# Will this change to a Trainium2 kernel pass its check?

The kernel runs 3 model parts in a row (starcoder3, gmlpb, pe) on the 8 cores of one Trainium2 chip. It is written with Tile and Bass and kept as a source tree under src/, which a build step joins into one file. The check builds it, runs it in the instruction-level simulator with the race detector on, and compares the outputs with a reference. The source before the change passes.

## The change

~~~diff
--- a/src/common/arena.py
+++ b/src/common/arena.py
@@ -1,7 +1,7 @@
 SIZES = {
     "w_q": 9216, "w_kv": 12288, "w_dn": 36864, "x": 6144, "x_own": 3072, "xr": 3840, "bo": 768, "w_up": 36864, "h": 24576, "h4": 6144,
     "mix_": 6144, "h2_": 6144, "w_o": 18432, "q": 3840, "k": 1280, "kv_own": 512, "kv_all": 4096, "kv": 2048, "kv4": 512,
-    "part0": 5120, "recv": 8192, "hid_own": 7680, "res": 7680, "part1": 5120, "x2rows": 6144, "rt_raw": 640, "rt_wide": 1280, "b_dn": 768,
+    "part0": 5120, "recv": 8192, "hid_own": 7680, "res": 7680, "part1": 5120, "x2rows": 6144, "cos_raw": 640, "cos_wide": 1280, "sin_raw": 640, "sin_wide": 1280, "b_dn": 768,
     "g_in": 24576, "g_out": 12288, "side": 4096, "gx": 1024, "gh": 512, "gate": 3072, "raw": 1024, "gated": 3072, "gt": 1536,
     "g_s": 3072, "b_s": 3072, "b_out": 1024, "b_in": 1024, "xb": 2048, "gy": 2048, "pos_rows": 1024, "pos_turn": 1024, "pos": 512,
     "pos_s": 512, "b_pos": 32, "gst": 32,
@@ -20,9 +20,9 @@
 END = I + 6144
 PLACES = (
     stack(A, "w_q0", "w_q1", "w_kv") | stack(A, "w_dn")
-    | stack(B, "x0", "x1", "x2", "x3", "x_own", "rt_raw", "rt_wide") | stack(B, "w_up") | stack(B, "p_qkv", "p_fold", "p_o", "p_up", "hp")
+    | stack(B, "x0", "x1", "x2", "x3", "x_own", "cos_raw", "cos_wide", "sin_raw", "sin_wide") | stack(B, "w_up") | stack(B, "p_qkv", "p_fold", "p_o", "p_up", "hp")
     | stack(C, "h", "h4") | stack(C, "h2_0", "h2_1", "h2_2", "h2_3", "h2_4")
-    | stack(C, "gh", "gate", "raw0", "raw1", "raw2", "gt", "g_s0", "b_s0", "g_s1", "b_s1", "b_out0", "b_out1", "b_in0", "b_in1", "xb", "gy0", "pos0", "pos1", "pos_s")
+    | stack(C, "g_s0", "b_s0", "b_out0", "b_in0", "pos0", "gh", "pos_s", "gt", "pos1") | stack(C + 12288, "gate", "raw0", "raw1", "raw2", "xb", "gy0", "g_s1", "b_s1", "b_out1", "b_in1")
     | stack(C, "px", "ph_own", "pqk", "pv", "p_mix", "p_xb", "p_xn", "p_h2own", "p_y", "p_ls_a", "p_b_o", "p_ls_m", "p_b_down", "p_hid")
     | stack(D, "mix_0", "mix_1", "mix_2", "mix_3", "mix_4", "w_o") | stack(D, "g_in", "g_out", "side0", "side1", "side2")
     | stack(D, "p_h2", "p_recv") | stack(D + 24576, "p_dn") | stack(D + 36864, "p_x2", "p_xd")
@@ -30,7 +30,8 @@
     | stack(G, "hid_own") | stack(H, "res") | stack(H, "part1", "gst0", "gst1", "b_pos0", "b_pos1", "pos_rows0") | stack(I, "x2rows")
 )
 SAME = {"x4": "mix_4", "gated": "gate", "pos_rows1": "pos_rows0", "pos_turn": "gt", "gx": "gt", "gy1": "gy0", "p_part": "p_qkv",
-        "mixg0": "raw0", "mixg1": "raw1", "p_low": "p_xb", "p_raw": "p_xn", "p_t": "p_xn"}
+        "mixg0": "raw0", "mixg1": "raw1", "p_low": "p_xb", "p_raw": "p_xn", "p_t": "p_xn",
+        "p_cos_raw": "cos_raw", "p_cos_wide": "cos_wide", "p_sin_raw": "sin_raw", "p_sin_wide": "sin_wide"}
 class Arena:
     def __init__(self, cx, pool):
         self.cx, self.pool = cx, pool
--- a/src/common/linear.py
+++ b/src/common/linear.py
@@ -1,5 +1,6 @@
 def accumulate(cx, out, pairs, start=True, stop=True):
     last = len(pairs) - 1
     for i, (lhsT, rhs) in enumerate(pairs):
-        cx.nc.tensor.matmul(out, lhsT, rhs, start=start and i == 0, stop=stop and i == last)
+        ins = cx.nc.tensor.matmul(out, lhsT, rhs, start=start and i == 0, stop=stop and i == last)
+    return ins
 
--- a/src/common/rope.py
+++ b/src/common/rope.py
@@ -10,13 +10,16 @@
     kept = work.tile(shape, BF16, name="rope_k", tag="rope_k", bufs=1)
     cx.nc.vector.tensor_tensor(kept[:], q, cos, op=ALU.mult)
     cx.nc.vector.tensor_tensor(out, kept[:], turned[:], op=ALU.add)
-def table(cx, arena, psum, src, tiles, copies, store):
+def load(cx, arena, name, src, tiles, copies, queue):
     nc, n = cx.nc, src.shape[1]
-    raw = arena.tile("rt_raw", [128, tiles, n], BF16)
-    nc.scalar.dma_start(out=raw[:], in_=src.rearrange("(t p) n -> p t n", p=128))
-    wide = arena.tile("rt_wide", [128, tiles, 128], BF16)
+    raw = arena.tile(f"{name}_raw", [128, tiles, n], BF16)
+    queue.dma_start(out=raw[:], in_=src.rearrange("(t p) n -> p t n", p=128))
+    wide = arena.tile(f"{name}_wide", [128, tiles, 128], BF16)
     for view, sign in copies(wide):
         nc.gpsimd.tensor_scalar(view, raw[:], float(sign), None, op0=ALU.mult)
+    return wide
+def table(cx, psum, wide, tiles, store):
+    nc = cx.nc
     for t in range(tiles):
         ps = psum.tile([128, 128], BF16, name="rt_ps", tag="tp")
         nc.tensor.transpose(ps[:], wide[:, t, :], cx.t["eye"][:])
--- a/src/common/stream.py
+++ b/src/common/stream.py
@@ -7,13 +7,12 @@
     def load(self, tile, pairs, after=None, queue=None):
         tc, queue = self.cx.tc, queue or self.cx.nc.sync
         sem, self.turn = self.sems[self.turn % RING], self.turn + 1
-        with tc.tile_critical(name=f"load{self.turn}", done={(sem, 16 * len(pairs)): [tile]}):
+        with tc.tile_critical(name=f"load{self.turn}", done={(sem, 16 * len(pairs)): [tile]}) as section:
             for out, src in pairs:
-                ins = queue.dma_start(out=out, in_=src)
-                ins.then_inc(sem, 16)
-                if after is not None:
-                    dep = mybir.DependencyInfo(mybir.DependencyClass.Sync, mybir.DependencyReason.DATA)
-                    tc.add_manual_dep(ins.ins, after.ins.name, dep, reason="held back")
+                queue.dma_start(out=out, in_=src).then_inc(sem, 16)
+        if after is not None:
+            dep = mybir.DependencyInfo(mybir.DependencyClass.Sync, mybir.DependencyReason.DATA)
+            tc.add_manual_dep(section, after.ins.name, dep, reason="held back")
 def cut(tile, src, pieces):
     step = src.shape[1] // pieces
     return [(tile[:, i : i + step, :], src[:, i : i + step, :]) for i in range(0, src.shape[1], step)]
--- a/src/gmlpb/flow.py
+++ b/src/gmlpb/flow.py
@@ -8,14 +8,9 @@
     vec["pos"] = position.flipped(cx, arena, psum, rows, b)
     position.bias(cx, work, rows, b_pos, vec["b_s"])
     return vec
-def prepare_all(cx, arena, work, psum):
-    return [prepare(cx, arena, work, psum, b) for b in range(c.BLOCKS)]
-def run(cx, arena, work, psum, tail, vecs, x):
+def run(cx, arena, work, psum, tail, b, x, vec, w):
     table, at = tail
-    for b in range(c.BLOCKS):
-        w_in, w_out = weights.load(cx, arena, b)
-        x = block(cx, arena, work, psum, b, x, vecs[b], w_in, w_out, table, at[f"{c.L}g_a{b}"], at[f"{c.L}b_a{b}"])
-    return x
+    return block(cx, arena, work, psum, b, x, vec, *w, table, at[f"{c.L}g_a{b}"], at[f"{c.L}b_a{b}"])
 def block(cx, arena, work, psum, b, x, vec, w_in, w_out, table, gain, bias):
     nc = cx.nc
     h = expand.enter(cx, arena, work, psum, x, table, gain, bias)
--- a/src/gmlpb/position.py
+++ b/src/gmlpb/position.py
@@ -5,9 +5,9 @@
     rows = arena.tile(f"pos_rows{b}", [c.TOK, c.T], BF16)
     b_pos = arena.tile(f"b_pos{b}", [c.TOK, 1], BF16)
     for t in range(c.TILES):
-        mine, at = slice(t * c.SHARE, (t + 1) * c.SHARE), bass.ds(cx.rank * c.SHARE + t * P, c.SHARE)
-        cx.nc.sync.dma_start(out=rows[mine], in_=cx.ins[f"{c.L}w_pos{b}"][at, :])
-        cx.nc.sync.dma_start(out=b_pos[mine], in_=cx.ins[f"{c.L}b_pos{b}"][at, :], allow_slow_non_contiguous=True)
+        mine, at = slice(t * c.SHARE, (t + 1) * c.SHARE), bass.ds(cx.rank_on(cx.nc.gpsimd) * c.SHARE + t * P, c.SHARE)
+        cx.nc.gpsimd.dma_start(out=rows[mine], in_=cx.ins[f"{c.L}w_pos{b}"][at, :])
+        cx.nc.gpsimd.dma_start(out=b_pos[mine], in_=cx.ins[f"{c.L}b_pos{b}"][at, :], allow_slow_non_contiguous=True)
     return rows, b_pos
 def flipped(cx, arena, psum, rows, b):
     turn = arena.tile("pos_turn", [c.TOK, c.KEYS, P], BF16)
--- a/src/pe/flow.py
+++ b/src/pe/flow.py
@@ -6,10 +6,11 @@
 def tables(cx, arena, keep, psum):
     pairs = lambda w: [w[:].rearrange("p t (h i two) -> p t h i two", h=c.HEADS, two=2)[:, :, h, :, k] for h in range(c.HEADS) for k in range(2)]
     for n, signs in (("cos", (1, 1, 1, 1)), ("sin", (-1, 1, -1, 1))):
+        wide = rope.load(cx, arena, f"p_{n}", cx.ins[c.L + n], c.TILES, lambda w: zip(pairs(w), signs), cx.nc.gpsimd)
         out = cx.t[f"p_{n}"] = keep.tile([P, c.T], BF16, name=f"p_{n}")
         seen = out[:].rearrange("p (r t q) -> p t r q", r=CORES, t=c.TILES)
         store = lambda t, ps: cx.nc.scalar.copy(seen[:, t], ps[:].rearrange("p (r q) -> p r q", r=CORES))
-        rope.table(cx, arena, psum, cx.ins[c.L + n], c.TILES, lambda w: zip(pairs(w), signs), store)
+        rope.table(cx, psum, wide, c.TILES, store)
 def run(cx, arena, work, psum, tail, y):
     table, at = tail
     y = y[: c.TOK]
--- a/src/schedule.py
+++ b/src/schedule.py
@@ -5,6 +5,7 @@
 from src.common.vectors import ColumnTable
 from src.gmlpb import config as gc
 from src.gmlpb import flow as gflow
+from src.gmlpb import weights as gweights
 from src.pe import config as pc
 from src.pe import flow as pflow
 from src.starcoder3 import config as sc
@@ -28,16 +29,23 @@
     consts.identity(cx, keep)
     s = sflow.Flow(cx, arena, keep, work, psum)
     star = [sc.L + n for n in ("b_a", "g_a", "b_q", "b_k", "b_v", "g_m", "b_m", "b_up")]
-    s.begin(lambda: column_table(cx, keep, psum, "star", cx.nc.scalar, star))
+    s.begin(lambda: column_table(cx, keep, psum, "star", cx.nc.gpsimd, star))
     s.first_half()
     consts.row_picks(cx, keep, gc.FF // gc.WIDE, gc.TOK)
     names = [gc.L + n + str(b) for b in range(gc.BLOCKS) for n in ("g_a", "b_a")] + [pc.L + n for n in ("g_a", "b_a", "b_q", "b_k", "b_v", "g_m", "b_m", "b_up")]
-    s.second_half()
-    tail = column_table(cx, keep, psum, "tail", cx.nc.sync, names)
+    tail = column_table(cx, keep, psum, "tail", cx.nc.gpsimd, names)
+    w, vec = {}, {}
+    def loads(b):
+        w[b] = gweights.load(cx, arena, b)
+    def prepare(b):
+        vec[b] = gflow.prepare(cx, arena, work, psum, b)
+    s.second_half(lambda: loads(0), lambda: prepare(0))
     s.behind()
-    prepared = gflow.prepare_all(cx, arena, work, psum)
     cx.fill(5)
-    y = gflow.run(cx, arena, work, psum, tail, prepared, s.edge())
+    x = gflow.run(cx, arena, work, psum, tail, 0, s.edge(), vec[0], w[0])
+    loads(1)
+    prepare(1)
+    y = gflow.run(cx, arena, work, psum, tail, 1, x, vec[1], w[1])
     pflow.tables(cx, arena, keep, psum)
     y2 = pflow.run(cx, arena, work, psum, tail, y)
     s.store(y, y2)
--- a/src/starcoder3/flow.py
+++ b/src/starcoder3/flow.py
@@ -20,13 +20,16 @@
         for t in (2, 3, 4):
             self.x[t] = ln_in.load(cx, arena, t)
         self.st = ln_in.own_stats(cx, self.work, self.own)
+    def rope_loads(self):
+        cx = self.cx
+        halves = lambda w: (w[:, :, : c.HD // 2], w[:, :, c.HD // 2 :])
+        load = lambda n, signs: rope.load(cx, self.arena, n, cx.ins[c.L + n], c.TILES, lambda w: zip(halves(w), signs), cx.nc.scalar)
+        self.wide = {"cos": load("cos", (1, 1)), "sin": load("sin", (-1, 1))}
     def rope_tables(self):
         cx = self.cx
-        halves = lambda w: (w[:, :, : c.HD // 2], w[:, :, c.HD // 2 :])
-        for n, signs in (("cos", (1, 1)), ("sin", (-1, 1))):
+        for n, wide in self.wide.items():
             out = cx.t[n] = self.keep.tile([P, c.T], BF16, name=f"s_{n}")
-            store = lambda t, ps: cx.nc.scalar.copy(out[:, c.cols(t)], ps[:])
-            rope.table(cx, self.arena, self.psum, cx.ins[c.L + n], c.TILES, lambda w: zip(halves(w), signs), store)
+            rope.table(cx, self.psum, wide, c.TILES, lambda t, ps: cx.nc.scalar.copy(out[:, c.cols(t)], ps[:]))
     def norm_in(self, t):
         i = slice(t, t + 1)
         ln_in.scale(self.cx, self.x[t], self.rstd[:, i], self.shift[:, i], on_act=t in (1, 3))
@@ -54,6 +57,8 @@
         self.mixes = [arena.tile(f"mix_{t}", [P, CORES, c.HEADS, P], BF16) for t in range(c.TILES)]
         with phase(cx, "main", [every_x[:], every[:]] + [m[:] for m in self.mixes[: c.MAIN]], 3 + c.MAIN) as link:
             ln_in.share(link, every_x, self.st)
+            consts.rest(cx, self.keep)
+            self.rope_loads()
             self.bias, fold_bias = fold.biases(cx, self.keep, psum, self.table, self.at)
             for i in range(c.HEADS):
                 fold_bias(i)
@@ -63,7 +68,6 @@
             self.norm_in(0)
             self.norm_in(1)
             self.flips(0)
-            consts.rest(cx, self.keep)
             self.all_queries(0)
             self.norm_in(2)
             self.rope_tables()
@@ -114,7 +118,7 @@
             send = lambda t=t, own=own: link.gather(self.mixes[t][:], own[:], "R p j n -> S p R j n")
             units += [attention.Unit(self.cx, self.work, self.psum, t, j, own, self.bias[:, 4:5], send if j == c.HEADS - 1 else None) for j in range(c.HEADS)]
         attention.run(self.cx, units, idle)
-    def second_half(self):
+    def second_half(self, loads, prepare):
         cx, arena = self.cx, self.arena
         self.b_dn = self.keep.tile([P, c.COLS], BF16, name="b_dn")
         spread(cx, self.b_dn[:], cx.ins[c.L + "b_down"], P, cx.nc.gpsimd)
@@ -134,13 +138,15 @@
             self.norm_mid(1, link)
             self.project(3, link)
             self.norm_mid(2, link)
-            weights.down(cx, arena)
-            self.up(0, [0, 1, 2])
+            gate = self.up(0, [0, 1, 2])
+            weights.down(cx, arena, gate)
             self.norm_mid(3, link)
             self.up(0, [3, 4, 5])
             self.project(4, link)
+            loads()
             self.up(1)
             self.norm_mid(4, link)
+            prepare()
             for t in (2, 3):
                 self.down(t - 2, 0, part[:, t - 2, :])
                 self.up(t)
@@ -160,7 +166,8 @@
         link.deal(self.x2rows[c.rows(t)], xb[:], "R (S q) n -> S q R n")
     def up(self, t, chunks=range(c.FCHUNKS)):
         for f in chunks:
-            mlp.up(self.cx, self.psum, t, self.h2[t], f, self.col("b_up", f))
+            last = mlp.up(self.cx, self.psum, t, self.h2[t], f, self.col("b_up", f))
+        return last
     def down(self, t, b, out):
         mlp.down(self.cx, self.psum, t, b, out)
     def edge(self):
--- a/src/starcoder3/mlp.py
+++ b/src/starcoder3/mlp.py
@@ -4,8 +4,9 @@
 def up(cx, psum, t, h, f, bias):
     ps = psum.tile([P, P], F32, name="up_ps", tag="mm")
     w = cx.t["w_up"]
-    linear.accumulate(cx, ps[:], [(w[:, r * c.PARTS + i, c.cols(f)], h[:, r, i, :]) for r in range(CORES) for i in range(c.PARTS)])
+    last = linear.accumulate(cx, ps[:], [(w[:, r * c.PARTS + i, c.cols(f)], h[:, r, i, :]) for r in range(CORES) for i in range(c.PARTS)])
     cx.nc.scalar.activation(cx.t["hid_own"][:, f, c.cols(t)], ps[:], ACT.Gelu_apprx_tanh, bias=bias, scale=1.0)
+    return last
 def down(cx, psum, t, b, out):
     ps = psum.tile([P, c.BLOCK], F32, name="dn_ps", tag="mm")
     block = slice(b * c.BLOCK, (b + 1) * c.BLOCK)
~~~

## Review

The diff re-places many tiles in src/common/arena.py and gives gate, raw and xb a new stack at C + 12288. This look reads that file whole: where do A to I start, how does stack lay out bytes, and does Arena guard two tiles that share bytes?

~~~text
$ cat -n src/common/arena.py | sed -n '1,75p'
1	SIZES = {
2	    "w_q": 9216, "w_kv": 12288, "w_dn": 36864, "x": 6144, "x_own": 3072, "xr": 3840, "bo": 768, "w_up": 36864, "h": 24576, "h4": 6144,
3	    "mix_": 6144, "h2_": 6144, "w_o": 18432, "q": 3840, "k": 1280, "kv_own": 512, "kv_all": 4096, "kv": 2048, "kv4": 512,
4	    "part0": 5120, "recv": 8192, "hid_own": 7680, "res": 7680, "part1": 5120, "x2rows": 6144, "rt_raw": 640, "rt_wide": 1280, "b_dn": 768,
5	    "g_in": 24576, "g_out": 12288, "side": 4096, "gx": 1024, "gh": 512, "gate": 3072, "raw": 1024, "gated": 3072, "gt": 1536,
6	    "g_s": 3072, "b_s": 3072, "b_out": 1024, "b_in": 1024, "xb": 2048, "gy": 2048, "pos_rows": 1024, "pos_turn": 1024, "pos": 512,
7	    "pos_s": 512, "b_pos": 32, "gst": 32,
8	    "p_qkv": 6144, "p_fold": 3072, "p_o": 16384, "p_up": 8192, "p_dn": 8192, "hp": 3072, "p_m": 768, "p_h2": 6144, "p_recv": 16384,
9	    "px": 1024, "ph_own": 384, "pqk": 1536, "pv": 768, "p_mix": 768, "p_xb": 4096, "p_x2": 4096, "p_xn": 2048, "p_h2own": 768,
10	    "p_hid": 3072, "p_part": 6144, "p_xd": 4096, "p_y": 2048, "p_ls_a": 2048, "p_b_o": 2048, "p_ls_m": 2048, "p_b_down": 2048,
11	}
12	def size(name):
13	    return SIZES[name] if name in SIZES else SIZES[name.rstrip("0123456789")]
14	def stack(at, *names):
15	    out = {}
16	    for n in names:
17	        out[n], at = at, at + -(-size(n) // 32) * 32
18	    return out
19	A, B, C, D, F, G, H, I = 0, 36864, 73728, 104448, 153600, 167936, 175616, 183296
20	END = I + 6144
21	PLACES = (
22	    stack(A, "w_q0", "w_q1", "w_kv") | stack(A, "w_dn")
23	    | stack(B, "x0", "x1", "x2", "x3", "x_own", "rt_raw", "rt_wide") | stack(B, "w_up") | stack(B, "p_qkv", "p_fold", "p_o", "p_up", "hp")
24	    | stack(C, "h", "h4") | stack(C, "h2_0", "h2_1", "h2_2", "h2_3", "h2_4")
25	    | stack(C, "gh", "gate", "raw0", "raw1", "raw2", "gt", "g_s0", "b_s0", "g_s1", "b_s1", "b_out0", "b_out1", "b_in0", "b_in1", "xb", "gy0", "pos0", "pos1", "pos_s")
26	    | stack(C, "px", "ph_own", "pqk", "pv", "p_mix", "p_xb", "p_xn", "p_h2own", "p_y", "p_ls_a", "p_b_o", "p_ls_m", "p_b_down", "p_hid")
27	    | stack(D, "mix_0", "mix_1", "mix_2", "mix_3", "mix_4", "w_o") | stack(D, "g_in", "g_out", "side0", "side1", "side2")
28	    | stack(D, "p_h2", "p_recv") | stack(D + 24576, "p_dn") | stack(D + 36864, "p_x2", "p_xd")
29	    | stack(F, "q", "k", "kv_own", "kv_all", "kv", "kv4") | stack(F, "part0", "recv", "p_m") | stack(G, "xr", "bo")
30	    | stack(G, "hid_own") | stack(H, "res") | stack(H, "part1", "gst0", "gst1", "b_pos0", "b_pos1", "pos_rows0") | stack(I, "x2rows")
31	)
32	SAME = {"x4": "mix_4", "gated": "gate", "pos_rows1": "pos_rows0", "pos_turn": "gt", "gx": "gt", "gy1": "gy0", "p_part": "p_qkv",
33	        "mixg0": "raw0", "mixg1": "raw1", "p_low": "p_xb", "p_raw": "p_xn", "p_t": "p_xn"}
34	class Arena:
35	    def __init__(self, cx, pool):
36	        self.cx, self.pool = cx, pool
37	    def tile(self, name, shape, dtype, sub=0):
38	        t = self.pool.tile(shape, dtype, name=name, offset=PLACES[SAME.get(name, name)] + sub)
39	        self.cx.t[name] = t
40	        return t
~~~

C is 73728 and D 104448. In the new stacks g_s0 to pos1 end at C + 11776, within h2_0 and h2_1 (2 x 6144), and b_in1 ends at C + 30720 = D. pos_rows0 lies at H + 5248 and res covers H to H + 7680. From the hunks in src/starcoder3/flow.py: who still uses h2, res, mix and w_o where loads and prepare now run?

~~~text
$ cat -n src/starcoder3/flow.py | sed -n '44,123p'
44	    def rotate(self, t):
45	        qkv.rotate_queries(self.cx, self.work, self.psum, t, self.raw)
46	    def first_half(self):
47	        cx, arena, work, psum = self.cx, self.arena, self.work, self.psum
48	        arena.tile("h", [P, c.CHUNKS, c.MAIN * P], BF16)
49	        arena.tile("h4", [P, c.CHUNKS, P], BF16)
50	        arena.tile("q", [P, c.HEADS, c.T], BF16)
51	        arena.tile("k", [P, c.TILES, P], BF16)
52	        every_x = self.keep.tile([P, c.MAIN, 2, 3 * 6], F32, name="every_x")
53	        every = arena.tile("kv_all", [P, CORES, 2, P], BF16)
54	        self.mixes = [arena.tile(f"mix_{t}", [P, CORES, c.HEADS, P], BF16) for t in range(c.TILES)]
55	        with phase(cx, "main", [every_x[:], every[:]] + [m[:] for m in self.mixes[: c.MAIN]], 3 + c.MAIN) as link:
56	            ln_in.share(link, every_x, self.st)
57	            self.bias, fold_bias = fold.biases(cx, self.keep, psum, self.table, self.at)
58	            for i in range(c.HEADS):
59	                fold_bias(i)
60	            for i in range(2):
61	                fold.gains(cx, cx.t[f"w_q{i}"], self.table, self.at["g_a"] + 12 * i)
62	            self.rstd, self.shift = ln_in.finish(cx, work, every_x)
63	            self.norm_in(0)
64	            self.norm_in(1)
65	            self.flips(0)
66	            consts.rest(cx, self.keep)
67	            self.all_queries(0)
68	            self.norm_in(2)
69	            self.rope_tables()
70	            self.flips(1)
71	            self.rotate(0)
72	            self.all_queries(1)
73	            self.norm_in(3)
74	            self.flips(2)
75	            self.rotate(1)
76	            for i in range(c.HEADS, c.HEADS + 2):
77	                fold_bias(i)
78	            fold.gains(cx, cx.t["w_kv"], self.table, self.at["g_a"])
79	            oproj.residual(cx, arena)
80	            weights.out(cx, arena)
81	            self.flips(3)
82	            self.all_queries(2)
83	            own, h = arena.tile("kv_own", [P, 2, P], BF16), qkv.own_tile(cx)
84	            qkv.key(cx, psum, h, own, self.bias[:, 3:4])
85	            qkv.value(cx, psum, h, own)
86	            link.gather(every[:], own[:], "R p a b -> S p R a b")
87	            self.rotate(2)
88	            weights.up(cx, arena)
89	            ln_in.scale_alone(cx, work, self.x[4])
90	            self.all_queries(3)
91	            self.last_tile()
92	            cx.fill(1.6)
93	            self.rotate(3)
94	            qkv.gathered(cx, arena, every)
95	            for t in range(c.MAIN):
96	                qkv.rotate_key(cx, work, psum, t)
97	            self.attend(range(c.MAIN), link, 0.7)
98	            cx.filler.drain()
99	    def last_tile(self):
100	        cx, t = self.cx, c.MAIN
101	        add, own = cx.filler.add, self.arena.tile("kv4", [P, 2, P], BF16)
102	        h = lambda k: cx.t["h4"][:, k, :]
103	        add(1.6, lambda: self.flips(t))
104	        add(1.6, lambda: qkv.key(cx, self.psum, h, own, self.bias[:, 3:4]))
105	        add(1.6, lambda: qkv.value(cx, self.psum, h, own))
106	        for j in range(c.HEADS):
107	            add(1.6, lambda j=j: self.queries(t, j))
108	        add(0.3, lambda: qkv.rotate_key(cx, self.work, self.psum, t))
109	        add(0.3, lambda: self.rotate(t))
110	    def attend(self, tiles, link, idle):
111	        units = []
112	        for t in tiles:
113	            own = self.work.tile([P, c.HEADS, P], BF16, name="mix_own", tag="mix_own")
114	            send = lambda t=t, own=own: link.gather(self.mixes[t][:], own[:], "R p j n -> S p R j n")
115	            units += [attention.Unit(self.cx, self.work, self.psum, t, j, own, self.bias[:, 4:5], send if j == c.HEADS - 1 else None) for j in range(c.HEADS)]
116	        attention.run(self.cx, units, idle)
117	    def second_half(self):
118	        cx, arena = self.cx, self.arena
119	        self.b_dn = self.keep.tile([P, c.COLS], BF16, name="b_dn")
120	        spread(cx, self.b_dn[:], cx.ins[c.L + "b_down"], P, cx.nc.gpsimd)
121	        self.stats = [self.keep.tile([P, CORES, 6], F32, name=f"sts{t}") for t in range(c.TILES)]
122	        self.h2 = [arena.tile(f"h2_{t}", [P, CORES, c.PARTS, P], BF16) for t in range(c.TILES)]
123	        self.x2rows = arena.tile("x2rows", [c.ROWS, CORES, c.COLS], BF16)
~~~

The first file gave the layout, and the rest of src/starcoder3/flow.py holds the second half, where the diff inserts loads() and prepare(). This look asks which tiles the lines after those two insertions still read or write, and how each phase closes.

~~~text
$ cat -n src/starcoder3/flow.py | sed -n '117,196p'
117	    def second_half(self):
118	        cx, arena = self.cx, self.arena
119	        self.b_dn = self.keep.tile([P, c.COLS], BF16, name="b_dn")
120	        spread(cx, self.b_dn[:], cx.ins[c.L + "b_down"], P, cx.nc.gpsimd)
121	        self.stats = [self.keep.tile([P, CORES, 6], F32, name=f"sts{t}") for t in range(c.TILES)]
122	        self.h2 = [arena.tile(f"h2_{t}", [P, CORES, c.PARTS, P], BF16) for t in range(c.TILES)]
123	        self.x2rows = arena.tile("x2rows", [c.ROWS, CORES, c.COLS], BF16)
124	        self.recv = arena.tile("recv", [c.ROWS, CORES, c.BLOCK], BF16)
125	        arena.tile("hid_own", [P, c.FCHUNKS, c.T], BF16)
126	        outs = [v[:] for t in range(c.TILES) for v in (self.stats[t], self.h2[t])] + [self.x2rows[:], self.mixes[4][:], self.recv[: c.MAIN_ROWS]]
127	        part = arena.tile("part0", [P, c.TILES, c.BLOCK], BF16)
128	        with phase(cx, "main", outs, 3 * c.TILES + 2) as link:
129	            self.project(0, link)
130	            self.project(1, link)
131	            self.attend([4], link, 0)
132	            self.norm_mid(0, link)
133	            self.project(2, link)
134	            self.norm_mid(1, link)
135	            self.project(3, link)
136	            self.norm_mid(2, link)
137	            weights.down(cx, arena)
138	            self.up(0, [0, 1, 2])
139	            self.norm_mid(3, link)
140	            self.up(0, [3, 4, 5])
141	            self.project(4, link)
142	            self.up(1)
143	            self.norm_mid(4, link)
144	            for t in (2, 3):
145	                self.down(t - 2, 0, part[:, t - 2, :])
146	                self.up(t)
147	            for t in (2, 3):
148	                self.down(t, 0, part[:, t, :])
149	            link.deal(self.recv[: c.MAIN_ROWS], part[:, : c.MAIN, :], "R (S q) t n -> S (t q) R n")
150	        self.flat = self.x2rows[:].rearrange("p r n -> p (r n)")
151	    def project(self, t, link):
152	        own = self.work.tile([P, 1, 6], F32, name="st_own", tag="st_own")
153	        oproj.tile(self.cx, self.psum, t, self.mixes[t], own)
154	        link.gather(self.stats[t][:], own[:, 0, :], "R p s -> S p R s")
155	    def norm_mid(self, t, link):
156	        cx = self.cx
157	        h = ln_mid.tile(cx, self.work, self.psum, t, self.stats[t][:], self.table, self.at["g_m"], self.at["b_m"])
158	        link.gather(self.h2[t][:], h[:], "R p a n -> S p R a n")
159	        xb = oproj.row_share(cx, self.work, t, self.b_dn)
160	        link.deal(self.x2rows[c.rows(t)], xb[:], "R (S q) n -> S q R n")
161	    def up(self, t, chunks=range(c.FCHUNKS)):
162	        for f in chunks:
163	            mlp.up(self.cx, self.psum, t, self.h2[t], f, self.col("b_up", f))
164	    def down(self, t, b, out):
165	        mlp.down(self.cx, self.psum, t, b, out)
166	    def edge(self):
167	        x = self.flat[:, : c.BLOCK]
168	        mlp.total(self.cx, self.psum, self.recv, x, slice(0, c.MAIN_ROWS))
169	        return x[: c.MAIN_ROWS]
170	    def behind(self):
171	        add, cx = self.cx.filler.add, self.cx
172	        self.part, self.dealt = {}, []
173	        for f in range(c.FCHUNKS):
174	            add(1.6, lambda f=f: self.up(4, [f]))
175	        for b in range(c.BLOCKS):
176	            tiles = [4] if b == 0 else list(range(c.TILES))
177	            add(0, lambda b=b: self.open_block(b))
178	            for i, t in enumerate(tiles):
179	                add(1.6, lambda b=b, i=i, t=t: self.down(t, b, self.part[b][:, i, :]))
180	            add(0, lambda b=b: self.deal_block(b), talks=True)
181	    def open_block(self, b):
182	        self.part[b] = self.arena.tile(f"part{(b + 1) % 2}", [P, c.TILES, c.BLOCK], BF16)
183	    def deal_block(self, b):
184	        cx, part = self.cx, self.part[b]
185	        every = cx.nc.dram_tensor(f"recv{b}", [c.SHARE if b == 0 else c.ROWS, CORES, c.BLOCK], BF16)
186	        with phase(cx, "main", [every[:, :, :]], 1) as link:
187	            if b == 0:
188	                link.deal(every[:, :, :], part[:, 0, :], "R (S q) n -> S q R n")
189	            else:
190	                link.deal(every[:, :, :], part[:], "R (S q) t n -> S (t q) R n")
191	        self.dealt.append((b, every))
192	        if len(self.dealt) > 1:
193	            self.finish_block()
194	    def finish_block(self):
195	        b, src = self.dealt.pop(0)
196	        rows = slice(c.MAIN_ROWS if b == 0 else 0, c.ROWS)
~~~

After prepare, the open phase still holds up(2), up(3), down and a deal; h2_0 and h2_1 are read earlier, yet h2_0, h2_1 and mixes[4] (D + 24576, shared with g_out) stay outputs of the open phase. Open: does phase guard its outputs at its close, and which counts, rank_on and manual dependencies does src define?

~~~text
$ grep -rnE 'def (phase|gather|deal|rank_on|load|cut|fill|drain|add|setup|close|spread|column_table|begin|rest|row_picks)|rank_on|tile_critical|add_manual_dep|class |phase\(' src
src/starcoder3/flow.py:7:class Flow:
src/starcoder3/flow.py:12:    def begin(self, table):
src/starcoder3/flow.py:55:        with phase(cx, "main", [every_x[:], every[:]] + [m[:] for m in self.mixes[: c.MAIN]], 3 + c.MAIN) as link:
src/starcoder3/flow.py:128:        with phase(cx, "main", outs, 3 * c.TILES + 2) as link:
src/starcoder3/flow.py:183:    def deal_block(self, b):
src/starcoder3/flow.py:186:        with phase(cx, "main", [every[:, :, :]], 1) as link:
src/starcoder3/flow.py:206:        with phase(cx, "main", [d[:, :, :] for d in dram], 3) as link:
src/starcoder3/ln_in.py:8:def load_own(cx, arena):
src/starcoder3/ln_in.py:15:            pairs.append((own[at : at + c.SHARE, :], cx.ins[c.L + "x"][bass.ds(cx.rank_on(queue) * c.SHARE + t * P, c.SHARE), h * HALF : (h + 1) * HALF]))
src/starcoder3/ln_in.py:18:def load(cx, arena, t):
src/starcoder3/attention.py:4:class Unit:
src/starcoder3/weights.py:6:def load(cx, arena, tile, shape, name, pieces, after=None):
src/starcoder3/qkv.py:26:    at = (cx.rank_on(cx.nc.tensor) % c.GROUP) * P
src/starcoder3/qkv.py:28:def gathered(cx, arena, every):
src/starcoder3/qkv.py:30:    at = (cx.rank_on(cx.nc.vector) // c.GROUP) * c.GROUP
src/pe/flow.py:21:    with phase(cx, "main", [h[:]], 1) as link:
src/pe/flow.py:32:    with phase(cx, "main", [m[:]], 1) as link:
src/pe/flow.py:38:    with phase(cx, "main", [h[:]], 1) as link:
src/pe/flow.py:48:    with phase(cx, "main", [every[:]], 2) as link:
src/pe/weights.py:28:def rest(cx, arena):
src/schedule.py:17:class Psum:
src/schedule.py:22:def column_table(cx, keep, psum, name, queue, names):
src/common/base.py:13:class Ctx:
src/common/base.py:17:        self.rank = self.rank_on(tc.nc.sync)
src/common/base.py:21:    def rank_on(self, engine):
src/common/arena.py:34:class Arena:
src/common/stream.py:3:class Stream:
src/common/stream.py:7:    def load(self, tile, pairs, after=None, queue=None):
src/common/stream.py:10:        with tc.tile_critical(name=f"load{self.turn}", done={(sem, 16 * len(pairs)): [tile]}):
src/common/stream.py:16:                    tc.add_manual_dep(ins.ins, after.ins.name, dep, reason="held back")
src/common/stream.py:17:def cut(tile, src, pieces):
src/common/consts.py:3:def fill_where(nc, out, pattern, compare, fill, base=0, rows=1):
src/common/consts.py:10:def row_picks(cx, pool, k, n):
src/common/consts.py:36:def rest(cx, pool):
src/common/vectors.py:2:class ColumnTable:
src/common/vectors.py:7:    def add(self, src, queue):
src/common/vectors.py:19:def spread(cx, out, src, rows, queue=None):
src/common/fill.py:1:class Filler:
src/common/fill.py:4:    def add(self, cost, fn, talks=False):
src/common/fill.py:6:    def fill(self, us):
(51 lines in all)
~~~

Those lines show the phase uses but not its definition, so whether it guards its outputs at its close is still open, and src/common/base.py:21 defines rank_on. This look asks how src/common puts semaphores, links, rank and table loads together, and which queue each load takes.

~~~text
$ grep -rnE '[a-z]' src/common/base.py
1:from concourse import mybir
2:from src.common.fill import Filler
3:from src.common.stream import Stream
4:BF16 = mybir.dt.bfloat16
5:F32 = mybir.dt.float32
6:I32 = mybir.dt.int32
7:ACT = mybir.ActivationFunctionType
8:ALU = mybir.AluOpType
9:AXIS = mybir.AxisListType
12:CHIP = [list(range(CORES))]
13:class Ctx:
14:    def __init__(self, tc, ins, outs):
15:        self.tc, self.nc, self.ins, self.outs = tc, tc.nc, ins, outs
16:        self.ranks = {}
17:        self.rank = self.rank_on(tc.nc.sync)
18:        self.t, self.turn, self.filler = {}, 0, Filler()
19:        self.fill = self.filler.fill
20:        self.stream = Stream(self)
21:    def rank_on(self, engine):
22:        if engine.engine not in self.ranks:
23:            self.ranks[engine.engine] = engine.partition_id()
24:        return self.ranks[engine.engine]
~~~

The listing of src/common/base.py shows rank_on but no phase. The gmlpb block starts moved: this look asks how its weights, position, expand and mixing code open arena tiles, phases and queues, so that loads(0), prepare(0), loads(1) and prepare(1) can be placed in time.

~~~text
$ grep -rnE 'arena\.tile|def |link\.|Link|[pP]hase|\.load\(|dma_start|PLACES|import|filler|fill\(|psum\.tile' src/gmlpb
src/gmlpb/expand.py:1:from src.common import evac, flip, linear, norm
src/gmlpb/expand.py:2:from src.common.base import ACT, BF16, F32, P
src/gmlpb/expand.py:3:from src.gmlpb import config as c
src/gmlpb/expand.py:4:def enter(cx, arena, work, psum, x, table, gain, bias):
src/gmlpb/expand.py:5:    xn = arena.tile("gx", [c.TOK, c.D], BF16)
src/gmlpb/expand.py:7:    cx.fill(3)
src/gmlpb/expand.py:9:    h = arena.tile("gh", [P, c.CHUNKS, c.TOK], BF16)
src/gmlpb/expand.py:13:def block(cx, psum, h, w_in, b_in, n, out):
src/gmlpb/expand.py:14:    ps = psum.tile([c.TOK, c.WIDE], F32, name="in_ps", tag="mm")
src/gmlpb/side.py:1:from src.common import linear, norm
src/gmlpb/side.py:2:from src.common.base import ALU, BF16, F32, P
src/gmlpb/side.py:3:from src.gmlpb import config as c
src/gmlpb/side.py:4:def statistics(cx, work, sides):
src/gmlpb/side.py:13:def scaled(cx, arena, work, pos, every):
src/gmlpb/side.py:15:    out = arena.tile("pos_s", [P, c.KEYS, c.TOK], BF16)
src/gmlpb/side.py:21:def center(cx, work, psum, pos_s, means):
src/gmlpb/side.py:22:    ps = psum.tile([c.TOK, 2], F32, name="cen_ps", tag="tp")
src/gmlpb/side.py:29:def mix(cx, arena, psum, n, pos_s, side, center, gain, bias, out):
src/gmlpb/side.py:30:    ps = psum.tile([c.TOK, c.WIDE], F32, name="mixg_ps", tag="mm")
src/gmlpb/side.py:32:    t = arena.tile(f"mixg{n % 2}", [c.TOK, c.WIDE], BF16)
src/gmlpb/contract.py:1:from src.common import evac, flip, linear
src/gmlpb/contract.py:2:from src.common.base import ALU, BF16, F32, P
src/gmlpb/contract.py:3:from src.gmlpb import config as c
src/gmlpb/contract.py:4:def flips(cx, arena, psum, gated):
src/gmlpb/contract.py:5:    return arena.tile("gt", [P, c.HALF // P, c.TOK], BF16)
src/gmlpb/contract.py:6:def turn(cx, psum, gated, gt, n):
src/gmlpb/contract.py:10:def out(cx, psum, gt, w_out, x, y):
src/gmlpb/contract.py:11:    ps = psum.tile([c.TOK, c.D], F32, name="outg_ps", tag="mm")
src/gmlpb/config.py:1:from src.common.base import CORES, P
src/gmlpb/config.py:13:def block(n):
src/gmlpb/flow.py:1:from src.common.base import ALU, BF16, CORES, F32, P
src/gmlpb/flow.py:2:from src.common.exchange import phase
src/gmlpb/flow.py:3:from src.gmlpb import config as c
src/gmlpb/flow.py:4:from src.gmlpb import contract, expand, position, side, weights
src/gmlpb/flow.py:5:def prepare(cx, arena, work, psum, b):
src/gmlpb/flow.py:7:    rows, b_pos = position.load(cx, arena, b)
src/gmlpb/flow.py:11:def prepare_all(cx, arena, work, psum):
src/gmlpb/flow.py:13:def run(cx, arena, work, psum, tail, vecs, x):
src/gmlpb/flow.py:16:        w_in, w_out = weights.load(cx, arena, b)
src/gmlpb/flow.py:19:def block(cx, arena, work, psum, b, x, vec, w_in, w_out, table, gain, bias):
(77 lines in all)
~~~

The grep showed phase imported from src/common/exchange.py; pos_turn and gx are tiles at gt. src/gmlpb/flow.py names the vectors and the exchange of a block, so this look asks: which tiles does prepare write, and which tile do peers write while prepare(1) runs?

~~~text
$ cat -n src/gmlpb/flow.py | sed -n '1,70p'
1	from src.common.base import ALU, BF16, CORES, F32, P
2	from src.common.exchange import phase
3	from src.gmlpb import config as c
4	from src.gmlpb import contract, expand, position, side, weights
5	def prepare(cx, arena, work, psum, b):
6	    vec = weights.vectors(cx, arena, b)
7	    rows, b_pos = position.load(cx, arena, b)
8	    vec["pos"] = position.flipped(cx, arena, psum, rows, b)
9	    position.bias(cx, work, rows, b_pos, vec["b_s"])
10	    return vec
11	def prepare_all(cx, arena, work, psum):
12	    return [prepare(cx, arena, work, psum, b) for b in range(c.BLOCKS)]
13	def run(cx, arena, work, psum, tail, vecs, x):
14	    table, at = tail
15	    for b in range(c.BLOCKS):
16	        w_in, w_out = weights.load(cx, arena, b)
17	        x = block(cx, arena, work, psum, b, x, vecs[b], w_in, w_out, table, at[f"{c.L}g_a{b}"], at[f"{c.L}b_a{b}"])
18	    return x
19	def block(cx, arena, work, psum, b, x, vec, w_in, w_out, table, gain, bias):
20	    nc = cx.nc
21	    h = expand.enter(cx, arena, work, psum, x, table, gain, bias)
22	    sides = [arena.tile(f"side{n}", [P, c.KEYS, c.WIDE], BF16) for n in range(c.SIDES)]
23	    raws = [arena.tile(f"raw{n}", [c.TOK, c.WIDE], BF16) for n in range(c.SIDES)]
24	    stats = arena.tile(f"gst{b}", [P, c.KEYS, 2], F32)
25	    with phase(cx, "main", [s[:] for s in sides] + [stats[:]], c.SIDES + 1) as link:
26	        for n in range(c.SIDES):
27	            expand.block(cx, psum, h, w_in, vec["b_in"], c.SIDES + n, raws[n][:])
28	            link.gather(sides[n][:], raws[n][:], "R t f -> S (R t f)", strict=False)
29	        own = side.statistics(cx, work, [r[:] for r in raws])
30	        link.gather(stats[:], own[:], "R t s -> S (R t s)", strict=False)
31	    gate = arena.tile("gate", [c.TOK, c.HALF], BF16)
32	    for n in range(c.SIDES):
33	        cols = c.block(n)
34	        expand.block(cx, psum, h, w_in, vec["b_in"], n, gate[:, cols])
35	        nc.vector.tensor_tensor(vec["g_s"][:, cols], vec["g_s"][:, cols], gate[:, cols], op=ALU.mult)
36	        nc.vector.tensor_tensor(vec["b_s"][:, cols], vec["b_s"][:, cols], gate[:, cols], op=ALU.mult)
37	    xb = arena.tile("xb", [c.TOK, c.D], F32)
38	    nc.gpsimd.tensor_tensor(xb[:], x, vec["b_out"][:], op=ALU.add)
39	    cx.fill(5)
40	    pos_s, means = side.scaled(cx, arena, work, vec["pos"], stats[:])
41	    center = side.center(cx, work, psum, pos_s, means)
42	    gated = arena.tile("gated", [c.TOK, c.HALF], BF16)
43	    gt = arena.tile("gt", [P, c.HALF // P, c.TOK], BF16)
44	    for n in range(c.SIDES):
45	        side.mix(cx, arena, psum, n, pos_s, sides[n], center, vec["g_s"], vec["b_s"], gated)
46	        contract.turn(cx, psum, gated, gt, n)
47	    y = arena.tile(f"gy{b}", [c.TOK, c.D], F32 if b == 0 else BF16)
48	    contract.out(cx, psum, gt, w_out, xb[:], y[:])
49	    return y[:]
~~~

The import at src/gmlpb/flow.py:2 points to src/common/exchange.py. This look asks how a phase signals its peers that its outputs may be written, how its counts are set, which engine waits, and whether gpsimd runs the sends that the new gpsimd loads now stand among.

~~~text
$ cat -n src/common/exchange.py | sed -n '1,80p'
1	from contextlib import contextmanager
2	from src.common.base import CHIP
3	class Link:
4	    def __init__(self, cc):
5	        self.cc, self.free = cc, list(cc.sems)
6	    def _send(self, out, src, strict, **form):
7	        sem = self.free.pop(0)
8	        inc = self.cc.remote_dma_broadcast_einops(out, src, remote_sem=sem, strict_dest=strict, **form)
9	        self.cc.wait_inc(sem, inc, acquire=[out])
10	    def gather(self, every, mine, pattern, strict=True, sizes=None):
11	        self._send(every, mine, strict, repeat=pattern, sizes=sizes)
12	    def deal(self, mine, every, pattern, strict=True, sizes=None):
13	        self._send(mine, every, strict, rearrange=pattern, sizes=sizes)
14	@contextmanager
15	def phase(cx, stream, outs, sends):
16	    with cx.tc.collective(replica_groups=CHIP, shared_outs=outs, sems=sends, stream=stream) as cc:
17	        link = Link(cc)
18	        cx.filler.inside += 1
19	        yield link
20	        cx.filler.inside -= 1
21	        assert not link.free, f"{stream}: {len(link.free)} sends missing"
~~~

The arena showed p_cos_raw at B + 27648 and p_up at B + 25600 to B + 33792, the same bytes. From the hunk in src/pe/flow.py: are the p weights loaded before or after tables, and which pe tiles are placed over the memory of the gmlpb blocks?

~~~text
$ cat -n src/pe/flow.py | sed -n '1,75p'
1	from src.common import rope
2	from src.common.base import ALU, BF16, CORES, P
3	from src.common.exchange import phase
4	from src.pe import attention, mlp, oproj, weights
5	from src.pe import config as c
6	def tables(cx, arena, keep, psum):
7	    pairs = lambda w: [w[:].rearrange("p t (h i two) -> p t h i two", h=c.HEADS, two=2)[:, :, h, :, k] for h in range(c.HEADS) for k in range(2)]
8	    for n, signs in (("cos", (1, 1, 1, 1)), ("sin", (-1, 1, -1, 1))):
9	        out = cx.t[f"p_{n}"] = keep.tile([P, c.T], BF16, name=f"p_{n}")
10	        seen = out[:].rearrange("p (r t q) -> p t r q", r=CORES, t=c.TILES)
11	        store = lambda t, ps: cx.nc.scalar.copy(seen[:, t], ps[:].rearrange("p (r q) -> p r q", r=CORES))
12	        rope.table(cx, arena, psum, cx.ins[c.L + n], c.TILES, lambda w: zip(pairs(w), signs), store)
13	def run(cx, arena, work, psum, tail, y):
14	    table, at = tail
15	    y = y[: c.TOK]
16	    w, bias = weights.folded(cx, arena, work, psum, weights.qkv(cx, arena), table, at)
17	    weights.rest(cx, arena)
18	    vec = weights.vectors(cx, arena)
19	    own = attention.enter(cx, arena, work, psum, y)
20	    h = arena.tile("hp", [P, CORES, c.HALF, c.TOK], BF16)
21	    with phase(cx, "main", [h[:]], 1) as link:
22	        link.gather(h[:], own[:], "R p k n -> S p R k n")
23	    cx.fill(4)
24	    q, k, v = attention.project(cx, arena, work, psum, h, w, bias)
25	    own = arena.tile("p_mix", [P, c.T], BF16)
26	    for head in range(c.HEADS):
27	        for t in range(c.TILES):
28	            attention.mix(cx, work, psum, q, k, v, own, head, t)
29	            cx.fill(1)
30	    xb = oproj.residual(cx, arena, y, vec)
31	    m = arena.tile("p_m", [P, CORES, c.TOK], BF16)
32	    with phase(cx, "main", [m[:]], 1) as link:
33	        link.deal(m[:], own[:], "R p (S n) -> S p R n")
34	    cx.fill(3)
35	    x2 = oproj.out(cx, arena, psum, m, xb, vec["ls_a"])
36	    own = oproj.enter(cx, arena, work, psum, x2, table, at[c.L + "g_m"], at[c.L + "b_m"])
37	    h = arena.tile("p_h2", [P, CORES, c.CHUNKS, c.TOK], BF16)
38	    with phase(cx, "main", [h[:]], 1) as link:
39	        link.gather(h[:], own[:], "R p k n -> S p R k n")
40	    cx.fill(5)
41	    hid = arena.tile("p_hid", [P, c.FCHUNKS, c.T], BF16)
42	    for f in range(c.FCHUNKS):
43	        mlp.up(cx, psum, h, f, table.col(at[c.L + "b_up"] + f), hid[:, f, :])
44	    xd = mlp.bias(cx, arena, x2, vec)
45	    part = arena.tile("p_part", [P, c.TILES, c.D], BF16)
46	    every = arena.tile("p_recv", [c.TOK, CORES, c.D], BF16)
47	    out = arena.tile("p_y", [c.TOK, c.D], BF16)
48	    with phase(cx, "main", [every[:]], 2) as link:
49	        for n in range(2):
50	            for j in range(c.TILES):
51	                mlp.down(cx, psum, hid, j, n, part[:, j, c.block(n)])
52	            link.deal(every[:, :, c.block(n)], part[:, :, c.block(n)], "R (S q) j n -> S (q j) R n")
53	    cx.fill(6)
54	    for n in range(2):
55	        mlp.total(cx, arena, psum, every, n, vec["ls_m"], xd, out)
56	    return out[:]
~~~

Tables come before the p_up load. New hazard: gy1 shares gy0, now C + 12288 + 3072 + 3 x 1024 + 2048 = C + 20480, and the p stack puts p_b_down at C + 19584, while pe/flow.py reads y at lines 19 and 30 after vectors. Does weights.vectors take p_b_down there, and how large?

~~~text
$ cat -n src/pe/weights.py | sed -n '1,50p'
1	from src.common import linear
2	from src.common.base import ALU, BF16, F32, P
3	from src.common.vectors import spread
4	from src.pe import config as c
5	def chunked(cx, name):
6	    return cx.ins[c.L + name].rearrange("(k p) n -> p k n", p=P)
7	def qkv(cx, arena):
8	    w = arena.tile("p_qkv", [P, c.CHUNKS, 3 * P], BF16)
9	    cx.stream.load(w, [(w[:, :, c.cols(i)], chunked(cx, n)) for i, n in enumerate(("w_q", "w_k", "w_v"))])
10	    return w
11	def folded(cx, arena, work, psum, w, table, at):
12	    nc = cx.nc
13	    out = arena.tile("p_fold", [P, c.HALF, 3 * P], BF16)
14	    gain, b_a = at[c.L + "g_a"], at[c.L + "b_a"]
15	    for k in range(c.HALF):
16	        low = arena.tile("p_low", [P, 3 * P], F32, k % 2 * 12 * P)
17	        nc.vector.tensor_scalar(low[:], w[:, k, :], table.col(gain + k), None, op0=ALU.mult)
18	        nc.vector.scalar_tensor_tensor(out[:, k, :], w[:, k + c.HALF, :], table.col(gain + k + c.HALF), low[:], op0=ALU.mult, op1=ALU.add)
19	    ba = work.tile([P, c.CHUNKS], BF16, name="p_ba", tag="p_ba")
20	    nc.vector.tensor_copy(ba[:], table.cols[:, b_a : b_a + c.CHUNKS])
21	    bias = work.tile([P, 3], F32, name="p_bias", tag="p_bias")
22	    for i, n in enumerate(("b_q", "b_k", "b_v")):
23	        ps = psum.tile([P, 1], F32, name="pb_ps", tag="tp")
24	        linear.accumulate(cx, ps[:], [(w[:, k, c.cols(i)], ba[:, k : k + 1]) for k in range(c.CHUNKS)])
25	        nc.vector.tensor_tensor(bias[:, i : i + 1], ps[:], table.col(at[c.L + n]), op=ALU.add)
26	    nc.vector.tensor_scalar(bias[:, 0:1], bias[:, 0:1], c.SCALE, None, op0=ALU.mult)
27	    return out, bias
28	def rest(cx, arena):
29	    for n, t, k, width in (("w_o", "p_o", c.CHUNKS, c.D), ("w_up", "p_up", c.CHUNKS, c.FCHUNKS * P), ("w_down", "p_dn", c.FCHUNKS, c.D)):
30	        w = arena.tile(t, [P, k, width], BF16)
31	        cx.stream.load(w, [(w[:], chunked(cx, n))])
32	def vectors(cx, arena):
33	    out = {}
34	    for n in ("ls_a", "b_o", "ls_m", "b_down"):
35	        out[n] = arena.tile(f"p_{n}", [c.TOK, c.D], BF16)
36	        spread(cx, out[n][:], cx.ins[c.L + n], c.TOK, cx.nc.gpsimd)
37	    return out
~~~

src/pe/weights.py:32-37 loads all four vectors as BF16 [TOK, D], p_b_down last, at C + 19584, before y is read at src/pe/flow.py:19 and 30. Open: both config values of D, and what Tile does with a tile placed on gy1 whose reads follow. This look asks which doc lines treat tiles placed by offset.

~~~text
$ grep -rnE '(offset.*(overlap|tile|release|evict|wait))|overlap.*(tile|offset|release)|(use|read|access).*after.*(release|free|evict)|released tile|no longer live|shared_outs' docs
(library or docs, not printed)
~~~

The grep pointed to docs/trainium-docs/programming-models/02-tile.md, lines 48 to 61 (Tile offsets) and 87 (peers' writes). This look asks there what happens to a read of a tile such as gy1 once a later tile at an overlapping offset has been written: is it a refusal, a cycle, or left for the simulator?

~~~text
$ cat -n docs/trainium-docs/programming-models/02-tile.md | sed -n '46,92p'
(library or docs, not printed)
~~~

The page says that the first write of a tile placed by offset waits for the last use of tiles written earlier on its bytes. Not read: src/pe/oproj.py, attention.enter, the store, and both values of D. Does the p_b_down load, placed on gy1, end the build in a cycle of waits?

## Verdict

1. The change re-places region C (src/common/arena.py:25), prepares gmlpb blocks separately and loads earlier.
2. Before, gy0, shared by gy1, lay at C + 26624, above p_hid, which ends at C + 24704. Now it lies at C + 12288 + 3072 + 3 x 1024 + 2048 = C + 20480. In the unchanged p stack p_b_down covers C + 19584 to C + 21632 by its size entry. If D is 512 in both configs, 128 bytes still overlap.
3. src/pe/weights.py:32-37 writes p_b_down on gpsimd, from src/pe/flow.py:18. y, which is gy1, is used at flow.py:19 and 30 and goes to s.store(y, y2). Nothing copies it first.
4. By the Tile page the write of p_b_down waits for the last use of gy1. Later work, mlp.bias at flow.py:44 with vec, likely needs p_b_down, and y2 follows from it. The store or the gpsimd order likely closes a cycle. This weighs most: deadlock. A scheduler that delays the load would escape it; this stays unread.
5. Block 0 tiles in region C end at C + 22528, below h2_4 at C + 24576. g_s1 to b_in1 reach D exactly. Tables run before p_up is loaded (flow.py:17).
6. Open: g_out on mix_4 and prepare(0) on h2_0 and h2_1 inside the open phase, pos_rows0 over res, the section dependency in Stream.load, the ring counts, and weights.down's signature.

Forecast: deadlock.

## The check

~~~text
tile_stack_starcoder3_gmlpb_pe.py: 38 modules, 1234 lines
E   concourse.bass_interp.DeadlockException: Deadlock detected!
E   Tile p_b_down_3471 (needed by I-3472, InstDMACopy from src/common/vectors.py:20) is waiting for a slot of tag 'offset=93312 bytes=2048 bufs=1 align_bytes=32' of pool 'arena' (bufs=1); live tiles on the bytes of that tag's free slots: gy1_3347.
E   If tiles on the same bytes must be live at the same time, give one of them other bytes, for example with offset= or a larger ring window.
Core 0 deadlocked waiting for tile slot p_b_down_3471 (space=SB, bytes=262144, tag=Some("offset=93312 bytes=2048 bufs=1 align_bytes=32_arena_97")) in I-3472
(cores stuck: [0]; every core's waits and its program are in check.log)
1 failed
~~~

## Finding the cause

The run answered yes: the build ends in a deadlock at p_b_down, offset 93312 = C + 19584 with C = 73728, against live gy1. This patch asks whether the check passes once gy0 stands last in its stack, above p_hid, which ends at C + 24704.

The message names p_b_down, 2048 bytes at offset 93312, needed by the DMA at src/common/vectors.py:20, and the live tile gy1 on its bytes. src/common/arena.py:25 of the change moved gy0, whose place gy1 shares, from C + 26624 to C + 20480, or 94208. p_b_down ends at 93312 + 2048 = 95360, so the two overlap. In src/pe/flow.py, vectors (line 18) loads p_b_down, while y, which is gy1, is passed to attention.enter (line 19) and to oproj.residual (line 30), and later to s.store. The load waits for the last use of gy1, and the work that reaches that use likely stands behind the load. Before the change gy1 lay above the whole p stack of region C, so p_b_down had no such wait for gy1.

~~~diff
--- a/src/common/arena.py
+++ b/src/common/arena.py
@@ -22,7 +22,7 @@
     stack(A, "w_q0", "w_q1", "w_kv") | stack(A, "w_dn")
     | stack(B, "x0", "x1", "x2", "x3", "x_own", "cos_raw", "cos_wide", "sin_raw", "sin_wide") | stack(B, "w_up") | stack(B, "p_qkv", "p_fold", "p_o", "p_up", "hp")
     | stack(C, "h", "h4") | stack(C, "h2_0", "h2_1", "h2_2", "h2_3", "h2_4")
-    | stack(C, "g_s0", "b_s0", "b_out0", "b_in0", "pos0", "gh", "pos_s", "gt", "pos1") | stack(C + 12288, "gate", "raw0", "raw1", "raw2", "xb", "gy0", "g_s1", "b_s1", "b_out1", "b_in1")
+    | stack(C, "g_s0", "b_s0", "b_out0", "b_in0", "pos0", "gh", "pos_s", "gt", "pos1") | stack(C + 12288, "gate", "raw0", "raw1", "raw2", "xb", "g_s1", "b_s1", "b_out1", "b_in1", "gy0")
     | stack(C, "px", "ph_own", "pqk", "pv", "p_mix", "p_xb", "p_xn", "p_h2own", "p_y", "p_ls_a", "p_b_o", "p_ls_m", "p_b_down", "p_hid")
     | stack(D, "mix_0", "mix_1", "mix_2", "mix_3", "mix_4", "w_o") | stack(D, "g_in", "g_out", "side0", "side1", "side2")
     | stack(D, "p_h2", "p_recv") | stack(D + 24576, "p_dn") | stack(D + 36864, "p_x2", "p_xd")
~~~

The deadlock at p_b_down goes away: gy0 and gy1 lie at C + 28672 to C + 30720, above the p stack and below D. The check likely passes. The remaining risk is a wait or race from the early loads that the first build failure hid.

~~~text
tile_stack_starcoder3_gmlpb_pe.py: 38 modules, 1234 lines
Relative error of output 0 in the simulator: 4.948e-03
Relative error of output 1 in the simulator: 7.250e-03
Relative error of output 2 in the simulator: 7.746e-03
1 passed
~~~

## Why

The change fails through src/common/arena.py:25. It moves gy0, whose place gy1 shares, from C + 26624 to C + 20480, while p_b_down keeps C + 19584 to C + 21632. src/pe/flow.py loads p_b_down at line 18 and passes y, which is gy1, on at lines 19 and 30. The build stopped with p_b_down waiting for its slot, gy1 live on those bytes. The patch put gy0 at C + 28672, which also shifted g_s1 to b_in1 down, and the check passed. The runs do not isolate which later use of gy1 closed the cycle.

With gy1 on bytes of p_b_down, loaded while y still had uses ahead, the build deadlocked; with gy1 above region C's p stack, as in the source before the change and in the patched version, the check passed.

Read before the verdict: src/common/arena.py:1-75, src/starcoder3/flow.py:44-123, src/starcoder3/flow.py:117-196, src/gmlpb/flow.py:1-70, src/common/exchange.py:1-80, src/pe/flow.py:1-75, src/pe/weights.py:1-50, docs/trainium-docs/programming-models/02-tile.md:46-92.
